# Will this change to a Trainium2 kernel pass its check?

The kernel runs 3 model parts in a row (ditxl, bertb, codegen350) on the 8 cores of one Trainium2 chip. It is written with Tile and Bass and kept as a source tree under src/, which a build step joins into one file. The check builds it, runs it in the instruction-level simulator with the race detector on, and compares the outputs with a reference. The source before the change passes.

## The change

~~~diff
--- a/src/bertb/ff.py
+++ b/src/bertb/ff.py
@@ -2,15 +2,15 @@
 from src.common.norm_t import Norm, affine, center, copies, mean_pe, scaled, variance
 from src.common.stream import RING
 from src.bertb import config as c
-UP, DOWN, STATS = (3, 0, 1), (4, 5), (6, 7)
+UP, DOWN, STATS = (0, 3, 1), (4, 5), (6, 7)
 PER = c.HC // 3
 def up(k):
     t, s, pe, act = k.t, k.s, k.pe, k.act
     pe.wait_ge(s.rows_u, 16)
     at = lambda q, i: k.bank(UP[q])[:, c.L * i : c.L * i + c.L]
     for q in range(3):
-        if q == 2:
-            pe.wait_ge(s.up_act, 9)
+        if q:
+            pe.wait_ge(s.up_act, 7 + q)
         for i in range(PER):
             m = PER * q + i
             pe.matmul(at(q, i), t.b_up[:], t.ident[: c.HC, m : m + 1].to_broadcast([c.HC, c.L]), start=i == 0, stop=False, skip_group_check=True)
--- a/src/bertb/out.py
+++ b/src/bertb/out.py
@@ -1,11 +1,10 @@
 from src.common import exchange
 from src.common.kernel import BF
 from src.bertb import config as c
-BANK = 2
-def rows(k):
+def rows(k, bank):
     t, s, pe, act = k.t, k.s, k.pe, k.act
     pe.wait_ge(s.bd_dve, 11)
-    ps = k.bank(BANK, dt=BF)[: c.L, : c.D]
+    ps = k.bank(bank, dt=BF)[: c.L, : c.D]
     for f in range(c.KC):
         last = pe.transpose(ps[:, 128 * f : 128 * f + 128], t.b_y[:, f, :], t.ident[:])
     last.then_inc(s.br_pe, 1)
--- a/src/codegen350/ff.py
+++ b/src/codegen350/ff.py
@@ -6,7 +6,7 @@
     t, s, pe = k.t, k.s, k.pe
     ps = k.bank(HID)[:, : 4 * c.B].rearrange("p (m b) -> p m b", m=4)
     if first == 0:
-        pe.wait_ge(s.late_f, 32)
+        pe.wait_ge(s.late_u, 16)
     for m in range(first, last_chunk):
         for j in range(c.KC):
             last = pe.matmul(ps[:, m, :], t.c_wup[:, j, 128 * m : 128 * m + 128], t.c_hT[:, j, :], start=j == 0, stop=j == c.KC - 1)
--- a/src/codegen350/load.py
+++ b/src/codegen350/load.py
@@ -9,14 +9,13 @@
     return tile[:], src.rearrange("b h (p two) e -> (h p) b (two e)", two=2)
 def keys(k, i):
     issue(k, c.KEYS[i], [piece(k, "k_past", i, (k.t.c_k0, k.t.c_k1, k.t.c_k2, k.t.c_k3)[i])])
-COUNTS = {"late_v": 96}
+COUNTS = {"late_f": 16, "late_v": 96}
 def qkv(k):
     for i, n in enumerate("qkv"):
         k.sp.dma_start(k.t.c_wqkv[:, i], k.ins["codegen350_w_" + n].rearrange("(k p) n -> p k n", p=128)).then_inc(k.s.late_q, 16)
-def ff(k):
-    for n in ("up", "down"):
-        dst = k.t.c_wup if n == "up" else k.t.c_wdn
-        k.sp.dma_start(dst[:], k.ins["codegen350_w_" + n].rearrange("(k p) n -> p k n", p=128)).then_inc(k.s.late_f, 16)
+def ff(k, i):
+    dst, name = ((k.t.c_wup, "w_up"), (k.t.c_wdn, "w_down"))[i]
+    k.sp.dma_start(dst[:], k.ins["codegen350_" + name].rearrange("(k p) n -> p k n", p=128)).then_inc((k.s.late_u, k.s.late_f)[i], 16)
 def values(k, i):
     k.sp.dma_start(*piece(k, "v_past", i, (k.t.c_v0, k.t.c_v1, k.t.c_v2, k.t.c_v3)[i])).then_inc(k.s.late_v, 16)
 def out(k):
--- a/src/common/sems.py
+++ b/src/common/sems.py
@@ -11,5 +11,5 @@
 CODEGEN350 = (
     "rows_c cr_pe cr_dve ck_pe ck_act ck_dve x_hand_c cl_pe cl_dve cl_act cq_pe cq_dve cq_act cs_pe cs_dve cs_act cf_pe cf_act cf_dve x_part x_out"
 ).split()
-NAMES = ["su_pool", "su_fix", "enda", "got0", "end", "got1", "end2", "late_q", "late_f", "late_v", "sent", "sent_h2", "sent_ff", "sent0", "own0", "sent1", "own1", "at_pe", "at_max", "at_row", "at_exp", "at_pv", "at_mix", *DITXL, *BERTB, *CODEGEN350, *STREAM]
+NAMES = ["su_pool", "su_fix", "enda", "got0", "end", "end2", "late_q", "late_u", "late_f", "late_v", "sent", "sent_h2", "sent_ff", "sent0", "own0", "sent1", "own1", "at_pe", "at_max", "at_row", "at_exp", "at_pv", "at_mix", *DITXL, *BERTB, *CODEGEN350, *STREAM]
 
--- a/src/plan.py
+++ b/src/plan.py
@@ -41,10 +41,10 @@
 assert received_end <= EARLY_AT + 2 * 6912 and k0_end <= MIDDLE_AT and weights_end <= k0_at and over_wo_end <= ff_at and k1_end <= ff_at + 10368
 assert c_acts_end <= k2_at and acts_end <= FIRST_AT, (c_acts_end - k2_at, acts_end - FIRST_AT)
 assert FREE >= 0, FREE
-LOADED = {"late_v": {"c_v0", "c_v1", "c_v2", "c_v3", "c_wo"}}
-LATE = LOADED["late_v"]
-NEW = {"c_nmax", "c_mrow", "c_ps", "c_dd", "c_u", "c_mix", "c_part", "b_out"}
+LOADED = {"late_f": {"c_wdn"}, "late_v": {"c_v0", "c_v1", "c_v2", "c_v3", "c_wo"}}
+LATE = LOADED["late_f"] | LOADED["late_v"]
+NEW = {"c_nmax", "c_mrow", "c_ps", "c_dd", "c_u", "c_mix", "c_part"}
 SUM = {"c_part", "c_pr", "c_blk", "c_y", "ident"}
 FIRST = {n for n, *_ in PLAN} - LATE - NEW - SUM | {"ident"}
-SECOND = NEW | LATE | {"c_sb", "c_nm", "c_p", "c_xm", "c_z", "c_v", "c_hid", "c_wdn", "c_hrow", "c_fr", "c_bdn", "ones", "ident", "b_y"}
+SECOND = NEW | LATE | {"c_sb", "c_nm", "c_p", "c_xm", "c_z", "c_v", "c_hid", "c_hrow", "c_fr", "c_bdn", "ones", "ident"}
 
--- a/src/schedule.py
+++ b/src/schedule.py
@@ -49,27 +49,29 @@
     down.down(k, 0, 6, 9)
     down.total(k, 0, 0), bqkv.hand_over(k, 0)
     down.total(k, 0, 1), bqkv.hand_over(k, 1)
-    for m in range(3):
+    for m in range(2):
         up.late(k, m, m + 1), up.gelu(k, 1, m, m + 1)
     k.act.preload_act_table_set("natural_log_exp_and_others")
 def bertb(k):
     bqkv.products(k), bqkv.empty(k)
     bheads.run(k, lambda: (down.total(k, 0, 2), boproj.residual(k)))
     boproj.send_mix(k, 8)
+    up.late(k, 2, 3)
+    k.pe.wait_ge(k.s.up_act, 6)
     up.late(k, 3, 1)
     k.pe.wait_ge(k.s.at_mix, 8)
     keys.turns(k, 0, (0, 4, 5))
     keys.turned(k, k.pe, 3)
     boproj.project(k)
+    k.pe.wait_ge(k.s.up_act, 7)
     up.late(k, 4, 2, 0, 4)
     boproj.ln_start(k)
     up.late(k, 4, 2, 4)
     boproj.ln_end(k)
-    k.pe.wait_ge(k.s.up_act, 8)
-    warm(k, 3, 3)
+    warm(k, 0, 6)
     rot.ranks(k), rot.masks(k)
     k.act.preload_act_table(ACT.Gelu_apprx_tanh)
-    up.gelu(k, 1, 3, 1), up.gelu(k, 1, 4, 2)
+    up.gelu(k, 1, 2, 3), up.gelu(k, 1, 3, 1), up.gelu(k, 1, 4, 2)
     ff.up(k), ff.residual(k)
     k.act.preload_act_table_set("natural_log_exp_and_others")
     keys.turns(k, 3, (6, 7))
@@ -90,16 +92,18 @@
     keys.turns(k, 8, (4,))
     k.pe.wait_ge(k.s.cr_dve, rot.COLUMNS)
     keys.turns(k, 9, (5,))
-    keys.turned(k, k.pe, 7)
-    keys.turns(k, 10, (6, 7))
-    keys.turned(k, k.pe, 12)
+    bout.rows(k, 3)
+    keys.turned(k, k.pe, 10)
     down.residual(k, 1)
 def codegen350(k):
     cqkv.ln_start(k)
+    k.pe.wait_ge(k.s.br_act, 1)
     down.down(k, 1, 7, 9)
     cqkv.ln_end(k)
+    k.pe.wait_ge(k.s.dn_dve, 18)
+    keys.turns(k, 10, (1, 2))
     k.pe.wait_ge(k.s.cr_dve, rot.ROT)
-    k.pe.wait_ge(k.s.dn_dve, 18)
+    keys.turned(k, k.pe, 12)
     cqkv.products(k)
     k.act.preload_act_table(ACT.Gelu_apprx_tanh)
     cff.up(k, 0, 2)
@@ -113,10 +117,8 @@
 def codegen350_end(k):
     scores.maximum(k)
     k.pe.wait_ge(k.s.ro_act, 4)
-    bout.rows(k)
     scores.exps(k)
     cff.share_start(k)
-    k.pe.wait_ge(k.s.br_act, 1)
     scores.values(k)
     cff.share(k)
 def program(k):
@@ -128,7 +130,7 @@
                 for out, src in pairs:
                     nc.sync.dma_start(out, src)
     used = lambda names: [v[:] for n, v in vars(t).items() if n in names]
-    first = {(s.enda, 1): used(FIRST) + [k.psum[:]], (s.got0, 1): [k.y0[:, :]]}
+    first = {(s.enda, 1): used(FIRST) + [k.psum[:]], (s.got0, 1): [k.y0[:, :], k.y1[:, :]]}
     for n, tensors in LOADED.items():
         first[getattr(s, n), COUNTS[n]] = used(tensors)
     with tc.tile_critical(name="layers", done=first):
@@ -141,13 +143,12 @@
         k.dve.wait_ge(s.ck_act, 6)
         k.dve.memset(t.c_nm[:], 0.0).then_inc(s.enda, 1)
         exchange.wait_rank0(k.sp, [s.x_y0_0, s.x_y0_1], 2, s.sent0, s.own0)
+        exchange.wait_rank0(k.sp, [s.x_y1_0], 1, s.sent1, s.own1)
         k.sp.nop().then_inc(s.got0, 1)
-    store((k.outs[0][:, :], k.y0[:, :]))
-    with tc.tile_critical(name="codegen350", done={(s.end, 1): used(SECOND) + [k.psum[:]], (s.got1, 1): [k.y1[:, :]]}):
+    store((k.outs[0][:, :], k.y0[:, :]), (k.outs[1][:, :], k.y1[:, :]))
+    with tc.tile_critical(name="codegen350", done={(s.end, 1): used(SECOND) + [k.psum[:]]}):
         codegen350_end(k)
         k.dve.memset(t.c_nm[:], 0.0).then_inc(s.end, 1)
-        exchange.wait_rank0(k.sp, [s.x_y1_0], 1, s.sent1, s.own1)
-        k.sp.nop().then_inc(s.got1, 1)
     with tc.tile_critical(name="sum", done={(s.end2, 1): used(SUM) + [k.psum[:]]}):
         cff.finish(k)
         k.sp.wait_ge(s.x_out, exchange.RECV)
@@ -155,5 +156,5 @@
         k.pool.wait_ge(s.sent, 10 * exchange.SENT)
         k.pool.wait_ge(s.sent_h2, 6 * exchange.SENT)
         k.pool.wait_ge(s.sent_ff, 6 * exchange.SENT)
-    store((k.outs[2].rearrange("t (r f) -> t r f", r=8), t.c_y[:]), (k.outs[1][:, :], k.y1[:, :]))
+    store((k.outs[2].rearrange("t (r f) -> t r f", r=8), t.c_y[:]))
 
--- a/src/stream_order.py
+++ b/src/stream_order.py
@@ -27,11 +27,12 @@
     g.qkv(k)
     wait(s.up_pe, 10)
     g.keys(k, 1)
+    wait(s.bu_pe, 3)
+    g.ff(k, 0)
     wait(s.x_hand_c, RECV)
-    g.ff(k)
     wait(s.bd_pe, 2)
     for i in range(4):
         g.values(k, i)
-    g.out(k)
+    g.ff(k, 1), g.out(k)
     wait(s.late_v, 96)
 
~~~

## Review

The change moves PSUM banks, splits the late_f semaphore, and moves the bertb output rows and stores. This read asks what order src/schedule.py gives to the engines before the change.

~~~text
$ cat -n src/schedule.py | sed -n '1,80p'
1	from concourse import mybir
2	from src.bertb import ff, qkv as bqkv
3	from src.bertb import heads as bheads
4	from src.bertb import oproj as boproj
5	from src.bertb import out as bout
6	from src.codegen350 import ff as cff
7	from src.codegen350 import keys, rot, scores
8	from src.codegen350 import qkv as cqkv
9	from src import stream_order as stream
10	from src.codegen350.load import COUNTS
11	from src.plan import FIRST, LOADED, SECOND, SUM
12	from src.common import exchange, setup
13	from src.common.warm import warm
14	from src.ditxl import columns, down, heads, ln1, load, mod, oproj, out, own, qkv, up
15	BF, ACT = mybir.dt.bfloat16, mybir.ActivationFunctionType
16	def first_vectors(k):
17	    mod.silu(k)
18	    load.short_rows(k)
19	    columns.first_biases(k, 6)
20	    mod.first(k, 7)
21	    load.late_rows(k)
22	def start(k):
23	    k.act.preload_act_table_set("exp_and_others")
24	    setup.constants(k)
25	    load.early(k)
26	    qkv.fixed(k)
27	    mod.cond(k, 7)
28	    k.act.preload_act_table_set("natural_log_exp_and_others")
29	    ln1.ln1(k, lambda: first_vectors(k), lambda: mod.first_total(k, 7))
30	    mod.first_columns(k, 7)
31	    mod.apply_first(k)
32	def ditxl(k):
33	    heads.run(k)
34	    oproj.send_mix(k)
35	    mod.second_total(k, 4)
36	    own.own_rows(k, 4)
37	    bqkv.columns(k, 4)
38	    oproj.project(k, 0), oproj.ln2_start(k, 0), oproj.ln2_end(k, 0), oproj.send_h2(k, 0)
39	    oproj.project(k, 1)
40	    up.up(k, 0)
41	    oproj.ln2_start(k, 1)
42	    up.up(k, 1)
43	    oproj.ln2_end(k, 1), oproj.send_h2(k, 1)
44	    k.act.preload_act_table(ACT.Gelu_apprx_tanh)
45	    up.up(k, 2)
46	    bqkv.fixed(k)
47	    down.residual(k, 0)
48	    down.down(k, 0, 0, 6)
49	    down.down(k, 0, 6, 9)
50	    down.total(k, 0, 0), bqkv.hand_over(k, 0)
51	    down.total(k, 0, 1), bqkv.hand_over(k, 1)
52	    for m in range(3):
53	        up.late(k, m, m + 1), up.gelu(k, 1, m, m + 1)
54	    k.act.preload_act_table_set("natural_log_exp_and_others")
55	def bertb(k):
56	    bqkv.products(k), bqkv.empty(k)
57	    bheads.run(k, lambda: (down.total(k, 0, 2), boproj.residual(k)))
58	    boproj.send_mix(k, 8)
59	    up.late(k, 3, 1)
60	    k.pe.wait_ge(k.s.at_mix, 8)
61	    keys.turns(k, 0, (0, 4, 5))
62	    keys.turned(k, k.pe, 3)
63	    boproj.project(k)
64	    up.late(k, 4, 2, 0, 4)
65	    boproj.ln_start(k)
66	    up.late(k, 4, 2, 4)
67	    boproj.ln_end(k)
68	    k.pe.wait_ge(k.s.up_act, 8)
69	    warm(k, 3, 3)
70	    rot.ranks(k), rot.masks(k)
71	    k.act.preload_act_table(ACT.Gelu_apprx_tanh)
72	    up.gelu(k, 1, 3, 1), up.gelu(k, 1, 4, 2)
73	    ff.up(k), ff.residual(k)
74	    k.act.preload_act_table_set("natural_log_exp_and_others")
75	    keys.turns(k, 3, (6, 7))
76	    ff.down(k)
77	    keys.turned(k, k.pe, 5)
78	    ff.ln_start(k)
79	    down.down(k, 1, 0, 2)
80	    ff.ln_end(k)
~~~

The change also reorders the end of src/schedule.py. This read asks what the second half holds: the codegen350 phases, the critical sections and the stores.

~~~text
$ cat -n src/schedule.py | sed -n '81,160p'
81	    cqkv.hand_over(k)
82	    k.pool.wait_ge(k.s.x_hand_c, exchange.RECV)
83	    out.rows(k, 0)
84	    down.down(k, 1, 2, 7)
85	    rot.rotation(k, 5)
86	    k.pe.wait_ge(k.s.bd_act, 5)
87	    k.pe.wait_ge(k.s.ro_act, 1)
88	    keys.turns(k, 5, (6, 7, 0))
89	    k.pe.wait_ge(k.s.ro_act, 2)
90	    keys.turns(k, 8, (4,))
91	    k.pe.wait_ge(k.s.cr_dve, rot.COLUMNS)
92	    keys.turns(k, 9, (5,))
93	    keys.turned(k, k.pe, 7)
94	    keys.turns(k, 10, (6, 7))
95	    keys.turned(k, k.pe, 12)
96	    down.residual(k, 1)
97	def codegen350(k):
98	    cqkv.ln_start(k)
99	    down.down(k, 1, 7, 9)
100	    cqkv.ln_end(k)
101	    k.pe.wait_ge(k.s.cr_dve, rot.ROT)
102	    k.pe.wait_ge(k.s.dn_dve, 18)
103	    cqkv.products(k)
104	    k.act.preload_act_table(ACT.Gelu_apprx_tanh)
105	    cff.up(k, 0, 2)
106	    scores.scores(k)
107	    cff.up(k, 2, 4), cff.gelu(k)
108	    k.act.preload_act_table_set("natural_log_exp_and_others")
109	    k.pe.wait_ge(k.s.cq_dve, 4)
110	    for p in range(3):
111	        down.total(k, 1, p)
112	    out.rows(k, 1)
113	def codegen350_end(k):
114	    scores.maximum(k)
115	    k.pe.wait_ge(k.s.ro_act, 4)
116	    bout.rows(k)
117	    scores.exps(k)
118	    cff.share_start(k)
119	    k.pe.wait_ge(k.s.br_act, 1)
120	    scores.values(k)
121	    cff.share(k)
122	def program(k):
123	    tc, nc, s, t = k.tc, k.nc, k.s, k.t
124	    k.y0, k.y1 = nc.dram_tensor("y0_rows", [768, 1152], BF), nc.dram_tensor("y1_rows", [384, 768], BF)
125	    def store(*pairs):
126	        for arm in tc.SwitchCoreId([mybir.EngineType.SP], n=128):
127	            if arm.logical % 8 == 0:
128	                for out, src in pairs:
129	                    nc.sync.dma_start(out, src)
130	    used = lambda names: [v[:] for n, v in vars(t).items() if n in names]
131	    first = {(s.enda, 1): used(FIRST) + [k.psum[:]], (s.got0, 1): [k.y0[:, :]]}
132	    for n, tensors in LOADED.items():
133	        first[getattr(s, n), COUNTS[n]] = used(tensors)
134	    with tc.tile_critical(name="layers", done=first):
135	        stream.stream(k)
136	        start(k)
137	        ditxl(k)
138	        bertb(k)
139	        codegen350(k)
140	        k.dve.wait_ge(s.ro_act, 4)
141	        k.dve.wait_ge(s.ck_act, 6)
142	        k.dve.memset(t.c_nm[:], 0.0).then_inc(s.enda, 1)
143	        exchange.wait_rank0(k.sp, [s.x_y0_0, s.x_y0_1], 2, s.sent0, s.own0)
144	        k.sp.nop().then_inc(s.got0, 1)
145	    store((k.outs[0][:, :], k.y0[:, :]))
146	    with tc.tile_critical(name="codegen350", done={(s.end, 1): used(SECOND) + [k.psum[:]], (s.got1, 1): [k.y1[:, :]]}):
147	        codegen350_end(k)
148	        k.dve.memset(t.c_nm[:], 0.0).then_inc(s.end, 1)
149	        exchange.wait_rank0(k.sp, [s.x_y1_0], 1, s.sent1, s.own1)
150	        k.sp.nop().then_inc(s.got1, 1)
151	    with tc.tile_critical(name="sum", done={(s.end2, 1): used(SUM) + [k.psum[:]]}):
152	        cff.finish(k)
153	        k.sp.wait_ge(s.x_out, exchange.RECV)
154	        k.sp.nop().then_inc(s.end2, 1)
155	        k.pool.wait_ge(s.sent, 10 * exchange.SENT)
156	        k.pool.wait_ge(s.sent_h2, 6 * exchange.SENT)
157	        k.pool.wait_ge(s.sent_ff, 6 * exchange.SENT)
158	    store((k.outs[2].rearrange("t (r f) -> t r f", r=8), t.c_y[:]), (k.outs[1][:, :], k.y1[:, :]))
~~~

The lines show that the new order runs bout.rows before down.residual(k, 1), gives it bank 3, and moves up.late of block 2. This read asks which banks the late products use in src/ditxl/up.py.

~~~text
$ cat -n src/ditxl/up.py | sed -n '1,80p'
1	from src.common import exchange
2	from src.common.kernel import ACT
3	from src.common.stream import RING
4	from src.ditxl import config as c
5	BANKS = (1, 2, 3, 6, 7)
6	def up(k, p):
7	    t, s, pe = k.t, k.s, k.pe
8	    if p == 0:
9	        pe.wait_ge(k.ring[c.WUP % RING], 16 * (c.WUP // RING + 1))
10	    pe.wait_ge(getattr(s, f"x_h2_0{p}"), exchange.RECV)
11	    for m, n in enumerate(c.CHUNKS):
12	        for j in range(3 * p, 3 * p + 3):
13	            last = pe.matmul(k.bank(BANKS[m])[:n, :384], t.d_wup[:, j, 128 * m : 128 * m + n], t.d_h2a0[:, :, j, :], start=j == 0, stop=j == c.KC - 1)
14	        if p == c.PIECES - 1:
15	            last.then_inc(s.up_pe, 1)
16	    if p == c.PIECES - 1:
17	        for m in range(5):
18	            gelu(k, 0, m, BANKS[m])
19	def gelu(k, u, m, bank):
20	    t, s, act, n = k.t, k.s, k.act, c.CHUNKS[m]
21	    act.wait_ge(s.up_pe, 5 * u + m + 1)
22	    act.activation(t.d_hid[:n, m, :], k.bank(bank)[:n, :384], ACT.Gelu_apprx_tanh, bias=t.d_cols[:n, c.B_UP + m : c.B_UP + m + 1]).then_inc(s.up_act, 1)
23	def late(k, m, bank, first=0, last_chunk=c.KC):
24	    t, s, pe, n = k.t, k.s, k.pe, c.CHUNKS[m]
25	    if m == 0:
26	        for p in range(c.PIECES):
27	            pe.wait_ge(getattr(s, f"x_h2_1{p}"), exchange.RECV)
28	        k.act.wait_ge(s.dn_pe, 9)
29	    for j in range(first, last_chunk):
30	        last = pe.matmul(k.bank(bank)[:n, :384], t.d_wup[:, j, 128 * m : 128 * m + n], t.d_h2a1[:, :, j, :], start=j == 0, stop=j == c.KC - 1)
31	    if last_chunk == c.KC:
32	        last.then_inc(s.up_pe, 1)
~~~

The wait values 6, 7, 8 and 9 on up_act matter for the new order. This read asks what src/bertb/ff.py waits for and which banks it writes.

~~~text
$ cat -n src/bertb/ff.py | sed -n '1,80p'
1	from src.common.kernel import ACT, ALU
2	from src.common.norm_t import Norm, affine, center, copies, mean_pe, scaled, variance
3	from src.common.stream import RING
4	from src.bertb import config as c
5	UP, DOWN, STATS = (3, 0, 1), (4, 5), (6, 7)
6	PER = c.HC // 3
7	def up(k):
8	    t, s, pe, act = k.t, k.s, k.pe, k.act
9	    pe.wait_ge(s.rows_u, 16)
10	    at = lambda q, i: k.bank(UP[q])[:, c.L * i : c.L * i + c.L]
11	    for q in range(3):
12	        if q == 2:
13	            pe.wait_ge(s.up_act, 9)
14	        for i in range(PER):
15	            m = PER * q + i
16	            pe.matmul(at(q, i), t.b_up[:], t.ident[: c.HC, m : m + 1].to_broadcast([c.HC, c.L]), start=i == 0, stop=False, skip_group_check=True)
17	    for q in range(3):
18	        for i in range(PER):
19	            m = PER * q + i
20	            if m % 6 == 0:
21	                n = c.WUP[m // 6]
22	                w = (t.b_wup0, t.b_wup1, t.b_wup2, t.b_wup3)[m // 6]
23	                pe.wait_ge(k.ring[n % RING], 16 * (n // RING + 1))
24	            for j in range(c.KC):
25	                if m == 0:
26	                    pe.wait_ge(s.bo_dve, 7 + j)
27	                last = pe.matmul(at(q, i), w[:, j, 128 * (m % 6) : 128 * (m % 6) + 128], t.b_x1[:, j, :], start=False, stop=j == c.KC - 1, skip_group_check=True)
28	        last.then_inc(s.bu_pe, 1)
29	        act.wait_ge(s.bu_pe, q + 1)
30	        act.activation(t.b_hid[:, PER * q : PER * q + PER, :], k.bank(UP[q])[:, : PER * c.L].rearrange("p (m l) -> p m l", l=c.L), ACT.Gelu_apprx_tanh).then_inc(s.bu_act, 1)
31	def residual(k):
32	    t, s, dve = k.t, k.s, k.dve
33	    dve.wait_ge(s.bo_dve, 12)
34	    dve.tensor_tensor(t.b_x1b[:], t.b_x1[:], t.b_cols[:, c.B_DOWN : c.B_DOWN + 6].unsqueeze(2).to_broadcast([128, c.KC, c.L]), ALU.add).then_inc(s.bd_dve, 1)
35	def down(k):
36	    t, s, pe, dve = k.t, k.s, k.pe, k.dve
37	    for q in range(3):
38	        pe.wait_ge(s.bu_act, q + 1)
39	        for n in ((0, 1), (2,), (3,))[q]:
40	            n = c.WDN[n]
41	            pe.wait_ge(k.ring[n % RING], 16 * (n // RING + 1))
42	        for f in range(c.KC):
43	            out = k.bank(DOWN[f // 3])[:, c.L * (f % 3) : c.L * (f % 3) + c.L]
44	            for j in range(PER * q, PER * q + PER):
45	                w = (t.b_wdn0, t.b_wdn1, t.b_wdn2, t.b_wdn3)[j // 6]
46	                last = pe.matmul(out, w[:, j % 6, 128 * f : 128 * f + 128], t.b_hid[:, j, :], start=j == 0 and f % 3 == 0, stop=j == c.HC - 1, skip_group_check=True)
47	            if q == 2 and f % 3 == 2:
48	                last.then_inc(s.bd_pe, 1)
49	    dve.wait_ge(s.bd_dve, 1)
50	    for g in range(2):
51	        dve.wait_ge(s.bd_pe, g + 1)
52	        f = slice(3 * g, 3 * g + 3)
53	        out = k.bank(DOWN[g])[:, : 3 * c.L].rearrange("p (f l) -> p f l", l=c.L)
54	        dve.tensor_tensor(t.b_r[:, f, :], out, t.b_x1b[:, f, :], ALU.add).then_inc(s.bd_dve, 1)
55	def ln(k):
56	    t, s = k.t, k.s
57	    return Norm(t.b_r[:], t.b_rb[:], t.b_c[:], t.b_sq[:], t.b_rstd[:], t.b_t[:], t.eps5[:], c.D, STATS, (s.bd_pe, s.bd_dve, s.bd_act), {"pe": 2, "dve": 1, "act": 0})
58	def ln_start(k):
59	    m = ln(k)
60	    copies(k, m, 2), mean_pe(k, m, 2), center(k, m, 2)
61	def ln_end(k):
62	    m, t = ln(k), k.t
63	    variance(k, m, 2), scaled(k, m, 2), affine(k, m, 2, t.b_y[:], t.b_cols[:, c.G_M : c.G_M + 6], t.b_cols[:, c.B_M : c.B_M + 6])
~~~

The output rows of bertb move from bank 2 to bank 3 and to an earlier place. This read asks which engines rows uses and what it waits for.

~~~text
$ cat -n src/bertb/out.py | sed -n '1,40p'
1	from src.common import exchange
2	from src.common.kernel import BF
3	from src.bertb import config as c
4	BANK = 2
5	def rows(k):
6	    t, s, pe, act = k.t, k.s, k.pe, k.act
7	    pe.wait_ge(s.bd_dve, 11)
8	    ps = k.bank(BANK, dt=BF)[: c.L, : c.D]
9	    for f in range(c.KC):
10	        last = pe.transpose(ps[:, 128 * f : 128 * f + 128], t.b_y[:, f, :], t.ident[:])
11	    last.then_inc(s.br_pe, 1)
12	    act.wait_ge(s.br_pe, 1)
13	    act.copy(t.b_out[:], ps).then_inc(s.br_act, 1)
14	    k.pool.wait_ge(s.br_act, 1)
15	    exchange.to_rank0(k, lambda r: k.y1[c.L * r : c.L * (r + 1), :], t.b_out[:], s.x_y1_0, s.sent1, s.own1)
~~~

The call keys.turns(k, 10, ...) changes its banks, its place and the waits around it. This read asks which banks and semaphore counts the turns and turned functions use.

~~~text
$ cat -n src/codegen350/keys.py | sed -n '1,80p'
1	from src.common.kernel import BF
2	from src.common.stream import RING
3	from src.codegen350 import config as c
4	GROUPS = c.B // c.GROUP
5	def tile(k, b):
6	    t = k.t
7	    return (t.c_k0, t.c_k1, t.c_k2, t.c_k3)[b // c.PIECE], b % c.PIECE
8	def key_t(k, b):
9	    v, i = tile(k, b)
10	    return v[:, i, :]
11	ORDER = (6, 7, 8, 9, 10, 11, 0, 1, 2, 3, 4, 5)
12	def turn(k, r, bank):
13	    s, pe, engine = k.s, k.pe, (k.act, k.dve)[r % 2]
14	    first = c.GROUP * ORDER[r]
15	    v, i = tile(k, first)
16	    if i == 0:
17	        n = c.KEYS[first // c.PIECE]
18	        pe.wait_ge(k.ring[n % RING], 16 * (n // RING + 1))
19	    ps = k.bank(bank, dt=BF)
20	    for b in range(c.GROUP):
21	        last = pe.transpose(ps[:, 128 * b : 128 * b + 128], v[:, i + b, :], k.t.ident[:])
22	    last.then_inc(s.ck_pe, 1)
23	    engine.wait_ge(s.ck_pe, r + 1)
24	    out, src = v[:, i : i + c.GROUP, :], ps.rearrange("p (b n) -> p b n", n=128)
25	    if engine is k.act:
26	        engine.copy(out, src).then_inc(s.ck_act, 1)
27	    else:
28	        engine.tensor_copy(out, src).then_inc(s.ck_dve, 1)
29	def turns(k, first, banks):
30	    for i, bank in enumerate(banks):
31	        turn(k, first + i, bank)
32	def turned(k, engine, n):
33	    engine.wait_ge(k.s.ck_act, (n + 1) // 2)
34	    engine.wait_ge(k.s.ck_dve, n // 2)
~~~

The change places the load of c_wup after bu_pe reaches 3. This read asks what stands around it in the queue of src/stream_order.py.

~~~text
$ cat -n src/stream_order.py | sed -n '1,45p'
1	from src.bertb import load as b
2	from src.codegen350 import load as g
3	from src.common.exchange import RECV
4	from src.ditxl import load as d
5	def stream(k):
6	    s, wait = k.s, k.sp.wait_ge
7	    d.first(k)
8	    d.rows(k)
9	    d.second(k)
10	    b.rows(k)
11	    b.first(k)
12	    g.rows(k)
13	    g.keys(k, 2)
14	    wait(s.x_mix0, RECV)
15	    b.up(k, 0), b.up(k, 1)
16	    wait(s.at_pv, 2)
17	    wait(s.x_h2_02, RECV)
18	    b.up(k, 2)
19	    wait(s.x_hand1, RECV)
20	    wait(s.op_pe, 10)
21	    b.up(k, 3), g.keys(k, 3), b.down(k, 0), g.keys(k, 0)
22	    wait(s.x_bmix, RECV)
23	    b.down(k, 1), b.down(k, 2)
24	    wait(s.rd_pe, 3)
25	    b.down(k, 3)
26	    wait(s.bo_pe, 3)
27	    g.qkv(k)
28	    wait(s.up_pe, 10)
29	    g.keys(k, 1)
30	    wait(s.x_hand_c, RECV)
31	    g.ff(k)
32	    wait(s.bd_pe, 2)
33	    for i in range(4):
34	        g.values(k, i)
35	    g.out(k)
36	    wait(s.late_v, 96)
~~~

Placement decides whether the earlier load of c_wup overwrites a live tensor. This read asks where c_wup, c_wdn, b_out and b_y lie according to src/plan.py.

~~~text
$ cat -n src/plan.py | sed -n '1,60p'
1	from concourse import mybir
2	from src.common.arena import BASE, END, run
3	from src.bertb import plan as b
4	from src.codegen350 import plan as c
5	from src.ditxl import plan as d
6	BF, F32 = mybir.dt.bfloat16, mybir.dt.float32
7	f, z = "load", "cout"
8	CONST, at = run(
9	    0,
10	    ("ident", [128, 128], BF, f, z), ("ones", [128, 128], BF, f, z), ("ident_f", [128, 128], F32, f, z), ("eps6", [128, 1], F32, f, z), ("eps5", [128, 1], F32, f, z),
11	)
12	D_COLS, at = d.columns(at)
13	B_COLS, at = b.columns(at)
14	C_CONSTS, EARLY_AT = c.consts(at)
15	EARLY, MIDDLE_AT = d.early(EARLY_AT)
16	D_FF, b_ff_at = d.ff(EARLY_AT)
17	B_FF, k0_at = b.ff(b_ff_at)
18	K0, k0_end = c.key(k0_at, 0, "oproj")
19	B_ROUND0, round0_end = b.over_round0(EARLY_AT)
20	C_RECEIVED, received_end = c.received(round0_end)
21	C_WO, _ = c.wo(EARLY_AT)
22	C_WEIGHTS, weights_end = c.weights(b_ff_at)
23	MIDDLE, ROWS_AT = d.middle(MIDDLE_AT)
24	ff_at = MIDDLE_AT + 20736
25	B_OVER_WO, over_wo_end = b.over_wo(MIDDLE_AT)
26	V012, _ = c.values(MIDDLE_AT, 0, 1, 2)
27	V3, _ = c.values(b_ff_at + 18432, 3)
28	C_VALUES = C_RECEIVED + V012 + V3 + C_WO
29	B_OVER_UP, k1_at = b.over_up(ff_at)
30	K1, k1_end = c.key(k1_at, 1, "bup")
31	ROWS, FIRST_AT = d.rows(ROWS_AT)
32	B_ACTS, acts_end = b.acts(ROWS_AT)
33	B_FIRST, k2_at = b.first(FIRST_AT)
34	C_WQKV, _ = c.wqkv(FIRST_AT)
35	C_ACTS, c_acts_end = c.acts(FIRST_AT + 13824)
36	K2, k3_at = c.key(k2_at, 2, "load")
37	K3, end = c.key(k3_at, 3, "load")
38	PLAN = CONST + D_COLS + B_COLS + C_CONSTS + EARLY + D_FF + B_FF + C_VALUES + C_WEIGHTS + MIDDLE + B_ROUND0 + B_OVER_WO + B_OVER_UP
39	PLAN += C_WQKV + ROWS + B_ACTS + B_FIRST + C_ACTS + K0 + K1 + K2 + K3
40	FREE = END - BASE - end
41	assert received_end <= EARLY_AT + 2 * 6912 and k0_end <= MIDDLE_AT and weights_end <= k0_at and over_wo_end <= ff_at and k1_end <= ff_at + 10368
42	assert c_acts_end <= k2_at and acts_end <= FIRST_AT, (c_acts_end - k2_at, acts_end - FIRST_AT)
43	assert FREE >= 0, FREE
44	LOADED = {"late_v": {"c_v0", "c_v1", "c_v2", "c_v3", "c_wo"}}
45	LATE = LOADED["late_v"]
46	NEW = {"c_nmax", "c_mrow", "c_ps", "c_dd", "c_u", "c_mix", "c_part", "b_out"}
47	SUM = {"c_part", "c_pr", "c_blk", "c_y", "ident"}
48	FIRST = {n for n, *_ in PLAN} - LATE - NEW - SUM | {"ident"}
49	SECOND = NEW | LATE | {"c_sb", "c_nm", "c_p", "c_xm", "c_z", "c_v", "c_hid", "c_wdn", "c_hrow", "c_fr", "c_bdn", "ones", "ident", "b_y"}
~~~

Bank use by the second down projection matters because the diff moves the output rows ahead of its blocks 7 and 8, and key turns 10 and 11 behind them. This read asks which banks and counts src/ditxl/down.py uses.

~~~text
$ cat -n src/ditxl/down.py | sed -n '1,80p'
1	from src.common import exchange
2	from src.common.kernel import ALU
3	from src.common.stream import RING
4	from src.ditxl import config as c
5	BANKS = ((0, 4, 5), (1, 2, 3))
6	SUM_BANKS = ((6, 7, 6), (1, 2, 1))
7	def down(k, u, first, last_chunk):
8	    t, s, pe, dve = k.t, k.s, k.pe, k.dve
9	    if first == 0:
10	        if u == 0:
11	            for i in (c.WDN, c.WDN + 1):
12	                pe.wait_ge(k.ring[i % RING], 16 * (i // RING + 1))
13	            pe.wait_ge(s.op_act, 12)
14	        else:
15	            dve.wait_ge(s.sent_ff, 3 * exchange.SENT)
16	    for m in range(first, last_chunk):
17	        if m >= 3:
18	            pe.wait_ge(s.dn_dve, 9 * u + m - 2)
19	        ps = k.bank(BANKS[u][m % 3])[:, :384]
20	        for j, n in enumerate(c.CHUNKS):
21	            if m == 0:
22	                pe.wait_ge(s.up_act, 5 * u + j + 1)
23	            mm = pe.matmul(ps, t.d_wdn[:n, j, 128 * m : 128 * m + 128], t.d_hid[:n, j, :], start=j == 0, stop=j == 4)
24	        mm.then_inc(s.dn_pe, 1)
25	        dve.wait_ge(s.dn_pe, 9 * u + m + 1)
26	        dve.tensor_copy(t.d_part[:, :, m, :], ps.rearrange("p (s l) -> p s l", s=8)).then_inc(s.dn_dve, 1)
27	        if m % 3 == 2:
28	            p = m // 3
29	            k.pool.wait_ge(s.dn_dve, 9 * u + m + 1)
30	            f = slice(m - 2, m + 1)
31	            exchange.scatter(k, (t.d_pr0, t.d_pr1)[u][:, :, f, :], t.d_part[:, :, f, :], getattr(s, f"x_ff_{u}{p}"), "R p S m l -> S p R m l", s.sent_ff)
32	def residual(k, u):
33	    t, dve = k.t, k.dve
34	    dve.tensor_tensor(t.d_r[:, u], t.d_r[:, u], t.d_mbd[:].unsqueeze(2).to_broadcast([128, c.KC, c.L]), ALU.add).then_inc(k.s.rd_dve, 1)
35	def total(k, u, p):
36	    t, s, pe, dve = k.t, k.s, k.pe, k.dve
37	    ps = k.bank(SUM_BANKS[u][p])[:, : 3 * c.L]
38	    f = slice(3 * p, 3 * p + 3)
39	    pe.wait_ge(getattr(s, f"x_ff_{u}{p}"), exchange.RECV)
40	    if u == 0:
41	        pe.wait_ge(s.up_act, 5)
42	    else:
43	        pe.wait_ge(s.dn_dve, 18)
44	    if p == 2:
45	        pe.wait_ge(s.rd_dve, 10 * u + 4)
46	    for r in range(8):
47	        mm = pe.matmul(ps, t.ident[:], (t.d_pr0, t.d_pr1)[u][:, r, f, :], start=r == 0, stop=r == 7)
48	    mm.then_inc(s.rd_pe, 1)
49	    dve.wait_ge(s.rd_pe, 3 * u + p + 1)
50	    if p == 0:
51	        dve.wait_ge(s.rd_dve, 10 * u + 1)
52	    for m in range(3):
53	        j = 3 * p + m
54	        dve.scalar_tensor_tensor(t.d_y[:, u, j, :], ps[:, c.L * m : c.L * m + c.L], t.d_mod[:, 3, j : j + 1], t.d_r[:, u, j, :], ALU.mult, ALU.add).then_inc(s.rd_dve, 1)
~~~

The lines put the late blocks in banks 1, 2, 3, 1, 2, the rows in bank 3 after down block 5 used it, and c.weights at b_ff_at. Open hazards are banks 1 to 3, the bytes under c_wup, c_wdn and b_out, the counts up_act, br_act and late_u, and the queues. This read asks how src/bertb/plan.py lays out its tensors.

~~~text
$ cat -n src/bertb/plan.py | sed -n '1,80p'
1	from concourse import mybir
2	from src.common.arena import run
3	from src.bertb.config import D, E, FF, HC, KC, L, NT, ROWS, T
4	BF, F32 = mybir.dt.bfloat16, mybir.dt.float32
5	def columns(at):
6	    return run(at, ("b_rows", [ROWS, 128], BF, "load", "qkv"), ("b_cols", [128, ROWS], F32, "qkv", "cout"), ("b_up", [HC, 128], BF, "load", "bup"))
7	UP, DN = [128, KC, 768], [128, 6, D]
8	def first(at):
9	    return run(
10	        at,
11	        ("b_wqkv", [128, 3, KC, 128], BF, "load", "bqkv"), ("b_wo", [128, KC, D], BF, "load", "boproj"), ("b_pT", [128, 2, NT, T], BF, "battn", "battn"),
12	        ("b_wup0", UP, BF, "load", "bup"), ("b_wup1", UP, BF, "load", "bup"),
13	    )
14	def ff(at):
15	    return run(at, ("b_wup2", UP, BF, "oproj", "bup"), ("b_wup3", UP, BF, "oproj", "bup"), ("b_wdn0", DN, BF, "oproj", "bdn"))
16	def over_round0(at):
17	    return run(at, ("b_wdn3", DN, BF, "bqkv", "bdn"))
18	def over_wo(at):
19	    return run(at, ("b_wdn1", DN, BF, "upc", "bdn"), ("b_wdn2", DN, BF, "upc", "bdn"), ("b_out", [L, D], BF, "bout", "bout"))
20	def over_up(at):
21	    return run(at, ("b_hid", [128, HC, L], BF, "bup", "bdn"), ("b_x1b", [128, KC, L], F32, "bup", "bdn"))
22	def acts(at):
23	    ch = [128, KC, L]
24	    return run(
25	        at,
26	        ("b_xa", [128, 8, KC, L], BF, "upc", "bqkv"),
27	        *((f"b_{n}{h}", [128, T], BF, "upc", "battn") for n in ("qT", "kT") for h in range(2)),
28	        ("b_vT", [128, T], BF, "bqkv", "bqkv"), ("b_vA", [128, NT, 2, E + 1], BF, "upc", "battn"),
29	        ("b_nmax", [128, 2 * NT], BF, "battn", "battn"), ("b_rec", [128, NT, 1], F32, "battn", "battn"),
30	        ("b_mix", [128, NT, 128], BF, "battn", "battn"), ("b_mr", [L, 8, 128], BF, "upc", "boproj"), ("b_mT", ch, BF, "boproj", "boproj"),
31	        ("b_xb", ch, F32, "bqkv", "boproj"), ("b_r", ch, F32, "boproj", "bdn"), ("b_rb", ch, BF, "boproj", "bdn"), ("b_c", ch, BF, "boproj", "bdn"),
32	        ("b_sq", ch, BF, "boproj", "bdn"), ("b_rstd", [128, L], F32, "boproj", "bdn"), ("b_t", ch, BF, "boproj", "bdn"),
33	        ("b_x1", ch, BF, "boproj", "bdn"), ("b_y", ch, BF, "bdn", "bout"),
34	    )
~~~

The bytes under c_wup and c_wdn also depend on the codegen350 plan. This read asks for the order and sizes inside weights, values, wo, acts and received.

~~~text
$ cat -n src/codegen350/plan.py | sed -n '1,80p'
1	from concourse import mybir
2	from src.common.arena import run
3	from src.codegen350.config import B, D, E, KC, PIECE, XC
4	BF, F32 = mybir.dt.bfloat16, mybir.dt.float32
5	CACHE = [128, PIECE, 128]
6	def consts(at):
7	    f, z = "load", "cout"
8	    return run(
9	        at,
10	        ("c_rot", [128, 128], BF, f, z), ("c_rot4", [128, 4, 128], BF, f, z), ("c_swap", [128, 64, 2], BF, f, z), ("c_row", [1, 2, 128], F32, f, z), ("c_cs", [1, 2, 16], BF, f, z),
11	        ("c_one", [1, 1], F32, f, z), ("c_csc", [128, 2], F32, f, z), ("c_hrow", [1, 2, 128], BF, f, z),
12	        ("c_first", [128, 1], F32, f, z), ("c_fr", [1, B], BF, f, z), ("c_bdn", [1, D], BF, f, z),
13	    )
14	def key(at, i, first):
15	    return run(at, (f"c_k{i}", CACHE, BF, first, "cattn"))
16	def received(at):
17	    return run(at, ("c_ya", [128, 8, XC, 48], BF, "boproj", "cqkv"))
18	def values(at, *pieces):
19	    return run(at, *((f"c_v{i}", CACHE, BF, "bout", "cattn") for i in pieces))
20	def wo(at):
21	    return run(at, ("c_wo", [128, 2, D], BF, "bout", "cout"))
22	def wqkv(at):
23	    return run(at, ("c_wqkv", [128, 3, KC, 128], BF, "bup", "cqkv"))
24	def weights(at):
25	    return run(at, ("c_wup", [128, KC, 512], BF, "bdn", "cattn"), ("c_wdn", [128, 4, D], BF, "bdn", "cout"))
26	def acts(at):
27	    f, x, h = "bdn", [128, XC, B], [128, B]
28	    return run(
29	        at,
30	        ("c_x", x, BF, "bout", "cout"), ("c_c", x, BF, "cqkv", "cqkv"), ("c_sq", x, BF, "cqkv", "cqkv"), ("c_rstd", h, F32, "cqkv", "cqkv"),
31	        ("c_t", x, BF, "cqkv", "cqkv"), ("c_hT", [128, KC, B], BF, "cqkv", "cattn"),
32	        ("c_q", h, BF, "cqkv", "cattn"), ("c_k", h, BF, "cqkv", "cattn"), ("c_v", [64, 2, B], BF, "cqkv", "cattn"), ("c_qbd", [128, 4, B], BF, "cqkv", "cattn"),
33	        ("c_z", [64, 2, B], BF, "cqkv", "cattn"), ("c_sb", [128, 2, B], BF, "cattn", "cattn"), ("c_nm", [B, 2], F32, "cattn", "cattn"),
34	        ("c_nmax", [B, 2], BF, "cattn", "cattn"), ("c_mrow", [1, 2, B], BF, "cattn", "cattn"), ("c_p", [128, 4, B], BF, f, "cattn"),
35	        ("c_ps", [128, 2, B], F32, "cattn", "cattn"), ("c_dd", [128, 2, B], F32, "cattn", "cattn"), ("c_u", [64, 2, B], F32, "cattn", "cattn"), ("c_mix", [128, 2, B], BF, "cattn", "cout"),
36	        ("c_hid", [128, 4, B], BF, "cattn", "cout"), ("c_xm", x, BF, "cqkv", "cout"), ("c_part", [B, D], BF, "cout", "cout"),
37	        ("c_pr", [B, 8, 128], BF, "cqkv", "cout"), ("c_blk", [B, 128], BF, "cout", "cout"), ("c_y", [B, 8, 128], BF, "cqkv", "cout"),
38	    )
~~~

The plans place c_wup over b_wup2, which bu_pe 3 releases. The rows, the turns and the down blocks share banks around the rotation. This read asks which banks, waits and counts src/codegen350/rot.py has.

~~~text
$ cat -n src/codegen350/rot.py | sed -n '1,80p'
1	from src.common.kernel import ALU
2	from src.codegen350 import config as c
3	def ranks(k):
4	    t, s, dve = k.t, k.s, k.dve
5	    for arm in dve.switch_core_id(n=128):
6	        one = 1.0 if arm.logical % 8 == 0 else 0.0
7	        dve.memset(t.c_first[:], one).then_inc(s.cr_dve, 1)
8	        dve.memset(t.c_fr[:], one).then_inc(s.cr_dve, 1)
9	def masks(k):
10	    t, s, dve = k.t, k.s, k.dve
11	    for out, value in (
12	        (t.c_rot4[:], 0.0), (t.c_row[:, 0, :], 1.0), (t.c_row[:, 1, :], 0.0), (t.c_one[:], 1.0), (t.c_hrow[:, 0, 0:64], 1.0), (t.c_hrow[:, 1, 64:128], 1.0),
13	        (t.c_hrow[:, 0, 64:128], 0.0), (t.c_hrow[:, 1, 0:64], 0.0),
14	    ):
15	        dve.memset(out, value).then_inc(s.cr_dve, 1)
16	def rotation(k, bank):
17	    t, s, dve, pe = k.t, k.s, k.dve, k.pe
18	    dve.wait_ge(s.rows_c, 48)
19	    dve.wait_ge(s.cr_dve, 10)
20	    for h in range(2):
21	        for odd in range(2):
22	            at = slice(64 * h + odd, 64 * h + 32, 2)
23	            dve.tensor_copy(t.c_row[:, 0, at], t.c_cs[:, 0, :]).then_inc(s.cr_dve, 1)
24	            dve.tensor_scalar(t.c_row[:, 1, at], t.c_cs[:, 1, :], -1.0 if odd else 1.0, None, ALU.mult).then_inc(s.cr_dve, 1)
25	    pe.wait_ge(s.cr_dve, 18)
26	    ps = k.bank(bank)[:, 0:2]
27	    for i in range(2):
28	        last = pe.matmul(ps[:, i : i + 1], t.c_row[:, i, :], t.c_one[:], start=True, stop=True)
29	    last.then_inc(s.cr_pe, 1)
30	    pairs = t.ident[:].rearrange("p (a two) -> p a two", two=2)
31	    dve.wait_ge(s.cr_pe, 1)
32	    dve.tensor_copy(t.c_csc[:], ps).then_inc(s.cr_dve, 1)
33	    dve.tensor_copy(t.c_swap[:, :, 0], pairs[:, :, 1]).then_inc(s.cr_dve, 1)
34	    dve.tensor_copy(t.c_swap[:, :, 1], pairs[:, :, 0]).then_inc(s.cr_dve, 1)
35	    dve.wait_ge(s.cr_dve, 21)
36	    dve.tensor_scalar(t.c_swap[:], t.c_swap[:], t.c_csc[:, 1:2], None, ALU.mult).then_inc(s.cr_dve, 1)
37	    dve.wait_ge(s.cr_dve, 22)
38	    swapped = t.c_swap[:].rearrange("p a two -> p (a two)")
39	    dve.scalar_tensor_tensor(t.c_rot[:], t.ident[:], t.c_csc[:, 0:1], swapped, ALU.mult, ALU.add).then_inc(s.cr_dve, 1)
40	    dve.wait_ge(s.cr_dve, 23)
41	    for i in range(4):
42	        h, r = i // 2, i % 2
43	        dve.tensor_copy(t.c_rot4[:, i, 64 * r : 64 * r + 64], t.c_rot[:, 64 * h : 64 * h + 64]).then_inc(s.cr_dve, 1)
44	    dve.memset(t.c_p[:], 0.0).then_inc(s.cr_dve, 1)
45	COLUMNS, ROT = 19, 28
~~~

In the changed order, rows writes bank 3 without a dn_dve 15 wait, after PE has waited for cr_dve 18 and 19. Completion order on DVE before cr_dve 19 stays open, likely in order. c_wdn under late_f at 16 also stays open, likely handled as the late_v tiles are. Question for the check: does the changed kernel pass?

## Verdict

1. Late block 2 moves behind the heads, still in bank 3. Blocks 3 and 4 rewrite banks 1 and 2 after up_act 6 and 7. In ff.up, banks 3 and 1 wait for up_act 8 and 9; Act runs the gelus for 2, 3, 4 first, so no cycle is seen.
2. bout.rows takes bank 3, last read by the copy of down block 5 (dn_dve 15). PE waits for cr_dve 19, issued later on DVE; no direct dn_dve 15 wait. In-order completion is likely but not read. Block 8 waits for br_act 1.
3. Turns 10 and 11 use banks 1 and 2 after dn_dve 18; turned 12 precedes the products.
4. c_wup takes 8192 bytes from b_ff_at, inside the 9216 of b_wup2, whose reads end at bu_pe 3. The queue wait follows the weight loads. late_u 16 has one load.
5. b_out starts 18432 bytes after MIDDLE_AT, behind b_wdn1 and b_wdn2; the values likely end there too.
6. c_wdn loses its PE wait; done on late_f 16 likely supplies it, as for late_v. This is open.
7. The y1 wait joins got0; its sends precede it. The weightiest risk is step 2, and it likely holds.

Forecast: passes.

## The check

~~~text
tile_stack_ditxl_bertb_codegen350.py: 43 modules, 1829 lines
Relative error of output 0 in the simulator: 2.491e-03
Relative error of output 1 in the simulator: 5.698e-03
Relative error of output 2 in the simulator: 7.306e-03
1 passed
~~~

## What the pass rests on

The check passed, so the open steps on completion order and c_wdn did not fail in it, though the pass does not show why. Question: is the moved br_act wait in src/schedule.py what orders the Act copy of bank 3 before down block 8 rewrites that bank?

bout.rows now puts the output rows into PSUM bank 3, and Act copies them to b_out and increments br_act. Down block 8 of the second half writes the same bank 3. Its own wait, dn_dve 15, counts DVE copies up to that of block 5, and the waits of PE in cqkv.ln_start concern cl_dve and cl_act 0. The wait of PE on br_act 1 is what orders the Act copy before block 8. Without it, the race detector should report the Act read and the PE write of bank 3 as unordered.

~~~diff
--- a/src/schedule.py
+++ b/src/schedule.py
@@ -97,7 +97,6 @@
     down.residual(k, 1)
 def codegen350(k):
     cqkv.ln_start(k)
-    k.pe.wait_ge(k.s.br_act, 1)
     down.down(k, 1, 7, 9)
     cqkv.ln_end(k)
     k.pe.wait_ge(k.s.dn_dve, 18)
~~~

The check should fail with RaceCondition from the race detector: the Act copy of src/bertb/out.py from PSUM bank 3 against a PE matmul of src/ditxl/down.py line 23 that writes bank 3.

~~~text
tile_stack_ditxl_bertb_codegen350.py: 43 modules, 1828 lines
E   concourse.bass_interp.WorkerRaceCondition: Worker process crashed during simulation: 3 (exit code 1), 4 (exit code 1), 5 (exit code 1), 6 (exit code 1), 8 (exit code 1)
E   Worker 3 raised bass_rust.PsumBankConflict: PSUM bank conflict (core 2): PE WRITE(banks) and the earlier Activation READ(banks) both use PSUM bank 3, partitions 0-31, and nothing orders them: the earlier instruction is Activation instruction #96 and engine PE is only synchronized with Activation instructions through #95. Two engines may not access one 2048-byte PSUM bank within the same 32-partition quadrant at the same time, reads included and whether or not their bytes overlap (here partitions 0-47 on Activation and 0-127 on PE): the bank is one single-ported RAM per partition and the hardware does not arbitrate. On trn2 the NEFF runs to completion and NRT reports TRAINIUM_NC_ERROR_TYPE_PSUM_COLLISION (NRT_EXEC_COMPLETED_WITH_ERR, code 1004), a colliding read can return corrupted data and a colliding Activation or DVE write is mostly dropped; measured for every pairing of a PE write, an Activation read or write and a DVE read or write in one block, clean across quadrants and across banks. Order the two with a semaphore wait, or put them on different banks. (neuron-cc's schedule
E   Prior Instruction I-4455 : ACT TensorCopy wait:S[br_pe]>=1 out=[dt.bfloat16@timed_kernel/b_out_176_set:[[768, 48], [1, 768]]] in=[dt.bfloat16@banks_set+3072:[[8192, 48], [1, 768]]]  update:S[br_act]++1 layer=timed_kernel
E   Current Instruction I-4745 :  PE Matmult wait:S[dn_dve]>=15 out=[dt.float32@banks_set+1536:[[4096, 128], [1, 384]]] in=[dt.bfloat16@timed_kernel/d_hid_156_set:[[1920, 128], [1, 384]], dt.bfloat16@timed_kernel/d_wdn_172_set+1024:[[5760, 128], [1, 128]]] start_tensor_calc=True stop_tensor_calc=False tile_size=(128, 128) tile_position=(0, 0)  layer=timed_kernel
E   Prior READ AP: PhysicalAccessPattern(ap=[[8192, 48], [1, 768]], offset=3072, dtype=dt.bfloat16, dynamic_ap_info=None, memref='banks', memsetref='banks_set', shape_register=None, bass_ap=None)
E   Current WRITE AP: PhysicalAccessPattern(ap=[[4096, 128], [1, 384]], offset=1536, dtype=dt.float32, dynamic_ap_info=None, memref='banks', memsetref='banks_set', shape_register=None, bass_ap=None)
E   Prior Instruction Traceback:
E     File "test_sim_stack_ditxl_bertb_codegen350.py", line 1161, in test_tile_stack_ditxl_bertb_codegen350
E       _rtest()
E     File "test_sim_stack_ditxl_bertb_codegen350.py", line 867, in test_tile_stack_ditxl_bertb_codegen350
E       _ret = tile_stack_ditxl_bertb_codegen350_kernel(tc, ins, outs)
E     File "src/main.py:27, in tile_stack_ditxl_bertb_codegen350_kernel
E       schedule__program(k)
E     File "src/schedule.py:139, in schedule__program
E       schedule__bertb(k)
E     File "src/schedule.py:95, in schedule__bertb
E       bertb_out__rows(k, 3)
E     File "src/bertb/out.py:12, in bertb_out__rows
E       act.copy(t.b_out[:], ps).then_inc(s.br_act, 1)
E   Current Instruction Traceback:
E     File "test_sim_stack_ditxl_bertb_codegen350.py", line 1161, in test_tile_stack_ditxl_bertb_codegen350
E       _rtest()
E     File "test_sim_stack_ditxl_bertb_codegen350.py", line 867, in test_tile_stack_ditxl_bertb_codegen350
E       _ret = tile_stack_ditxl_bertb_codegen350_kernel(tc, ins, outs)
E     File "src/main.py:27, in tile_stack_ditxl_bertb_codegen350_kernel
E       schedule__program(k)
E     File "src/schedule.py:140, in schedule__program
E       schedule__codegen350(k)
E     File "src/schedule.py:100, in schedule__codegen350
E       ditxl_down__down(k, 1, 7, 9)
E     File "src/ditxl/down.py:23, in ditxl_down__down
E       mm = pe.matmul(ps, t.d_wdn[:n, j, 128 * m : 128 * m + 128], t.d_hid[:n, j, :], start=j == 0, stop=j == 4)
E   (The other workers' errors are in this exception's `raised`, and on stderr.)
1 failed
~~~

## Why

In the changed kernel, bout.rows in src/bertb/out.py puts the output rows into PSUM bank 3, and Act copies them to b_out and increments br_act. Down block 8 in src/ditxl/down.py writes bank 3 again, and its own wait, dn_dve 15, counts DVE copies. In src/schedule.py, PE waits for br_act 1 before that block. With just this wait removed, worker 3 raised PsumBankConflict on the Act read and the PE write of bank 3. The runs do not isolate the other changes, such as the bu_pe 3 wait ahead of the c_wup load, or late_f 16 for c_wdn.

In both versions that passed, PE waited for br_act 1 between the Act copy of the rows and the next PE write to their bank; without that wait, the changed kernel failed.

Read before the verdict: src/schedule.py:1-80, src/schedule.py:81-160, src/ditxl/up.py:1-80, src/bertb/ff.py:1-80, src/bertb/out.py:1-40, src/codegen350/keys.py:1-80, src/stream_order.py:1-45, src/plan.py:1-60, src/ditxl/down.py:1-80, src/bertb/plan.py:1-80, src/codegen350/plan.py:1-80, src/codegen350/rot.py:1-80.
